# Will this change to a Trainium2 kernel pass its check?

The kernel runs 3 model parts in a row (loftr, citri, dsdec) on the 8 cores of one Trainium2 chip. It is written with Tile and Bass and kept as a source tree under src/, which a build step joins into one file. The check builds it, runs it in the instruction-level simulator with the race detector on, and compares the outputs with a reference. The source before the change passes.

## The change

~~~diff
--- a/src/citri/down.py
+++ b/src/citri/down.py
@@ -3,7 +3,7 @@
 from src.citri.plan import WDOWN
 from src.common import stream
 from src.common.gemm import block, product
-from src.common.ops import AF, OP, spread
+from src.common.ops import AF, OP
 W, BANK = 14, 5
 def begin(k, n):
     a = k.a
@@ -43,15 +43,6 @@
         nc.scalar.wait_ge(k.pe, n.pe + i + 1)
         nc.scalar.activation(out=a.psend[:, o, :], in_=out, func=AF.Identity, bias=a.vc2[:, at:at + 1]).then_inc(k.act, 1)
     return n._replace(pe=n.pe + len(blocks), act=n.act + len(blocks))
-def rest(k, n):
-    pool, a = k.nc.gpsimd, k.a
-    pool.wait_ge(k.dve, n.dve)
-    pool.wait_ge(k.pair.parts, HALF)
-    pool.tensor_tensor(a.yT[:], a.precv[:], spread(a.gl[:, 2, :], 2, 128), OP.mult).then_inc(k.pool, 1)
-    pool.wait_ge(k.pool, n.pool + 1)
-    z = a.yT[:].rearrange("p (h b) t -> p h b t", h=2)
-    pool.tensor_tensor(z, z, spread(a.y0o[:], 1, 2), OP.add).then_inc(k.pool, 1)
-    return n._replace(pool=n.pool + 2)
 def own(k, n, blocks):
     for o in blocks:
         ins = product(k, k.a.f32(6 + o // 4)[:, o % 4 * 128:o % 4 * 128 + 128], ((block(k.a.wdown, i, o), k.a.hid2[:, i, 0, 0:128]) for i in range(8)))
@@ -59,11 +50,20 @@
             ins.then_inc(k.pe, 1)
             n = n._replace(pe=n.pe + 1)
     return n
-def gated(k, n, pe, pool):
+def scaled(k, n, pe):
+    for o in range(8):
+        k.nc.scalar.wait_ge(k.pe, pe - 1 + o // 4)
+        k.nc.scalar.mul(k.a.yT[:, o, :], k.a.f32(6 + o // 4)[:, o % 4 * 128:o % 4 * 128 + 128], k.a.gl[:, 2, o:o + 1]).then_inc(k.act, 1)
+    return n._replace(act=n.act + 8)
+def gated(k, n, act):
     nc, a = k.nc, k.a
-    nc.vector.wait_ge(k.pool, pool)
+    nc.vector.wait_ge(k.pair.parts, HALF)
     for o in range(8):
-        nc.vector.wait_ge(k.pe, pe - 1 + o // 4)
-        nc.vector.scalar_tensor_tensor(a.y1T[:, o, :], a.f32(6 + o // 4)[:, o % 4 * 128:o % 4 * 128 + 128], a.gl[:, 2, o:o + 1], a.yT[:, o, :], OP.mult, OP.add).then_inc(k.dve, 1)
-    return n._replace(dve=n.dve + 8)
+        nc.vector.scalar_tensor_tensor(a.y1T[:, o, :], a.precv[:, o, :], a.gl[:, 2, o:o + 1], a.y0o[:, o % 4, :], OP.mult, OP.add).then_inc(k.dve, 1)
+    nc.vector.wait_ge(k.act, act)
+    for h in range(2):
+        s = slice(4 * h, 4 * h + 4)
+        nc.vector.wait_ge(k.dve, n.dve + 4 * h + 4)
+        nc.vector.tensor_tensor(a.y1T[:, s, :], a.y1T[:, s, :], a.yT[:, s, :], OP.add).then_inc(k.dve, 1)
+    return n._replace(dve=n.dve + 10)
 
--- a/src/citri/load.py
+++ b/src/citri/load.py
@@ -10,6 +10,7 @@
 def taps(k, n):
     k.nc.tensor.wait_ge(k.small.taps, 16)
     k.nc.tensor.wait_ge(k.act, n.act)
+    k.nc.tensor.wait_ge(k.dve, n.dve)
     return consts.turn(k, n, k.a.vr2, 88, 7, k.a.vc2[:, 0:88])
 def columns(k, n):
     k.nc.tensor.wait_ge(k.small.citri, 112)
--- a/src/citri/out.py
+++ b/src/citri/out.py
@@ -1,7 +1,7 @@
 def turn(k, n, dve, mark):
     nc, a = k.nc, k.a
     for b in range(8):
-        nc.tensor.wait_ge(k.dve, dve - 7 + b)
+        nc.tensor.wait_ge(k.dve, dve - 1 + b // 4)
         ins = nc.tensor.transpose(a.bf(6)[:, b * 128:b * 128 + 128], a.y1T[:, b, :], a.ident[:])
     ins.then_inc(k.pe, 1)
     nc.scalar.wait_ge(k.pe, n.pe + 1)
--- a/src/citri/plan.py
+++ b/src/citri/plan.py
@@ -1,8 +1,8 @@
-WUP, WDOWN, WSQ, WEX = 4, 6, 7, 8
+WUP, WDOWN, WSQ, WEX = 11, 13, 14, 15
 DENSE = (
-    "ones10 vc2 diag wup wdown wsq wex vr3 vc3 csb cs turn ub mu2 c2 c2q rs3 gb2 hid2 pat wq3 qs qpad whose "
+    "ones10 vc2 diag wup wdown wsq wex vr3 vc3 csb cs turn ub mu2 c2 c2q rs3 gb2 hid2 pat wq3 rot lat2 lat3 lat4 lat5 latT2 qs qpad whose "
 )
 PAIR = (
-    "ident brow pat y0o gb2 h3p psend vc2 wup wdown wsq ysb wgate wupg wuk wukT wkv lat0 lat1 lat2 lat3 lat4 lat5 rot latT0 latT1 "
+    "ident brow pat y0o gb2 h3p psend vc2 wdown wsq ysb wuk wukT wkv lat3 lat4 lat5 latT3 latT4 latT5 "
 )
 
--- a/src/common/arena.py
+++ b/src/common/arena.py
@@ -47,18 +47,18 @@
 ]
 W1 = [("wk", [128, 4, 512], BF), ("wv", [128, 4, 512], BF), ("wq", [128, 4, 512], BF), ("wo", [128, 4, 512], BF)]
 W1B = [("wdown", [128, 8, 1024], BF)]
+W1C = [("wupg", [128, 16, 384], BF)]
 W2 = [("wmup", [128, 4, 1024], BF), ("wmdown", [128, 8, 512], BF)]
 W2B = [("wgate", [128, 16, 384], BF), ("hidall", [128, 8, 144], BF), ("fall", [128, 8, 96], BF)]
 W3 = [("wup", [128, 8, 1024], BF)]
 W3B = [(f"wuv{b}", [128, 2048], BF) for b in range(4)]
-W4 = [("wupg", [128, 16, 384], BF)]
+W4 = [(f"latT{b}", [128, 4, 512], BF) for b in range(3)]
 DIAG = [("diag", [128, 8, 11, 128], BF)]
-DIAGB = [(f"latT{b}", [128, 4, 512], BF) for b in range(6)]
-OWN = [("wq3", [128, 16, 384], BF), ("wsq", [128, 8, 128], BF), ("wex", [128, 1024], BF), *((f"lat{b}", [128, 4, 512], BF) for b in range(6)),
+DIAGB = [("wq3", [128, 16, 384], BF), ("wo3", [128, 16, 256], BF)]
+DIAGC = [("wdown3", [128, 24, 256], BF)]
+OWN = [*((f"latT{b}", [128, 4, 512], BF) for b in range(3, 6)), ("wsq", [128, 8, 128], BF), ("wex", [128, 1024], BF), *((f"lat{b}", [128, 4, 512], BF) for b in range(6)),
        ("rot", [128, 6, 4, 64], BF),
        ("wkv", [128, 16, 72], BF), ("wuk", [128, 4, 2, 128], BF), ("wukT", [128, 2, 512], BF)]
-LATE = [("wdown3", [128, 24, 256], BF)]
-LATE2 = [("wo3", [128, 16, 256], BF)]
 def plan():
     spots, marks = {}, {}
     def put(mark, base, items, room=None):
@@ -75,15 +75,16 @@
     put("act3b", c, ACT3B, 12832)
     e = put("w1", d, W1)
     put("w1b", d, W1B, e - d)
+    put("w1c", d, W1C, e - d)
     f = put("w2", e, W2)
     put("w2b", e, W2B, f - e)
     h = put("w3", f, W3)
     put("w3b", f, W3B, h - f)
     f = put("w4", h, W4)
-    g = max(put("diag", f, DIAG), put("diagb", f, DIAGB))
+    g = put("diag", f, DIAG)
+    put("diagb", f, DIAGB, g - f)
+    put("diagc", f, DIAGC, 12288)
     put("own", g, OWN)
-    put("late", g, LATE, 12288)
-    put("late2", spots["rot"][0], LATE2, 9472)
     return spots, marks
 class Arena:
     def __init__(self, nc):
--- a/src/common/exchange.py
+++ b/src/common/exchange.py
@@ -1,7 +1,9 @@
 from src.common.cores import CHIP_ARMS, engines, target
 EVERY = [list(range(8))]
-def broadcast(tc, *moves):
+def broadcast(tc, *moves, before=None):
     with tc.collective(replica_groups=EVERY, shared_outs=[dst for dst, _, _ in moves], sems=len(moves)) as cc:
+        if before:
+            before()
         incs = [cc.remote_dma_broadcast_einops(dst, src, remote_sem=recv, **pattern) for (dst, src, pattern), recv in zip(moves, cc.sems)]
         for (dst, _, _), recv, inc in zip(moves, cc.sems, incs):
             cc.wait_inc(recv, inc, acquire=[dst])
--- a/src/dsdec/cache.py
+++ b/src/dsdec/cache.py
@@ -13,7 +13,7 @@
         for h in range(2):
             k.nc.tensor.wait_ge(*((k.dve, dve) if h else (k.act, act)))
             if h == 0:
-                stream.wait(k.nc.tensor, k, LAT + first + i)
+                stream.wait(k.nc.tensor, k, LAT[first + i])
             cols = [slice(128 * (2 * h + c), 128 * (2 * h + c) + 128) for c in range(2)]
             transposes.turn(k, pair[h], ((k.a.lat[first + i][:, j, cols[c]], c * 512 + j * 128) for c in range(2) for j in range(4))).then_inc(k.pe, 1)
     return n._replace(pe=n.pe + 2 * len(banks))
--- a/src/dsdec/load.py
+++ b/src/dsdec/load.py
@@ -4,18 +4,17 @@
     return tile[:, :, 0:352], k.ins["dsdec_w_" + name].rearrange("(b p) c -> p b c", p=128), ()
 def values(k, b):
     return k.a.wuv[b][:], k.ins["dsdec_w_uv"].rearrange("(b p) h e -> p b (h e)", p=128)[:, b], ()
-def second(k):
-    a, ins = k.a, k.ins
-    return [(a.wq3[:], ins["dsdec_w_q"].rearrange("(b p) c -> p b c", p=128), ()), (a.wuk[:], ins["dsdec_w_uk"].rearrange("(b p) h e -> p b h e", p=128), ()),
-            *(cache(k, b) for b in range(2))]
-def rest(k):
-    return [*(cache(k, b) for b in range(2, 6)), (k.a.rot[:], k.ins["dsdec_rot_past"].rearrange("b (p j) c -> p b j c", p=128), ())]
+def keys(k):
+    return k.a.wuk[:], k.ins["dsdec_w_uk"].rearrange("(b p) h e -> p b h e", p=128), ()
+def second(k, conv):
+    return [(k.a.wq3[:], k.ins["dsdec_w_q"].rearrange("(b p) c -> p b c", p=128), ((k.pe, conv),)),
+            (k.a.rot[:], k.ins["dsdec_rot_past"].rearrange("b (p j) c -> p b j c", p=128), ())]
 def latent(k):
     k.nc.sync.dma_start(out=k.a.wkv[:], in_=k.ins["dsdec_w_kv"].rearrange("(b p) c -> p b c", p=128)).then_inc(k.small.latent, 16)
 def third(k):
-    return [columns_of(k, k.a.wgate, "gate"), columns_of(k, k.a.wupg, "up")]
+    return [*(values(k, b) for b in range(4)), columns_of(k, k.a.wgate, "gate")]
 def fourth(k):
-    return [*(values(k, b) for b in range(4)), (k.a.wo3[:], k.ins["dsdec_w_o"].rearrange("(b p) c -> p b c", p=128), ())]
+    return [(k.a.wo3[:], k.ins["dsdec_w_o"].rearrange("(b p) c -> p b c", p=128), ()), columns_of(k, k.a.wupg, "up")]
 def sixth(k):
     w = k.ins["dsdec_w_down"].rearrange("(r i) c -> i r c", r=8)
     t = k.a.wdown3[:].rearrange("p (r o) c -> p r o c", o=3)
--- a/src/dsdec/plan.py
+++ b/src/dsdec/plan.py
@@ -1,11 +1,10 @@
-WQ, WUK, LAT, ROT, WGATE, WUP, WUV, WO, WDOWN = 9, 10, 11, 17, 18, 19, 20, 24, 25
+LAT, WUK, WQ, ROT, WUV, WGATE, WO, WUP, WDOWN = (1, 2, 3, 5, 6, 7), 8, 16, 17, 18, 22, 23, 24, 25
 GATE = (
-    "ident eps e2r sq sqb vc2 gl wex x3f x3 x3q xg vc3 r3 r3c ones10 wq3 wkv qn qr turn wukT rot rotT lat2 lat3 lat4 lat5 latT2 latT3 latT4 latT5 wgate wupg "
-    "wdown hid2 precv yT y0o y1T "
+    "ident eps e2r sq sqb vc2 gl wex x3f x3 x3q xg vc3 r3 r3c ones10 wq3 wkv qn qr turn wukT rot rotT wuv0 wuv1 wuv2 wuv3 wgate wdown hid2 precv yT y0o y1T "
 )
 ATTEND = (
     "ones5 ident eps qall qpad kvall latn lsq gc krt turn latT0 latT1 latT2 latT3 latT4 latT5 rotT newT P smx dg PT whose pn PTn lat0 lat1 lat2 lat3 lat4 lat5 ctxT wuv0 wuv1 wuv2 "
-    "wuv3 wo3 fall "
+    "wuv3 wo3 wupg fall "
 )
 PROJECT = (
     "ones5 wo3 mixall "
--- a/src/dsdec/query.py
+++ b/src/dsdec/query.py
@@ -57,7 +57,7 @@
     nc.vector.wait_ge(k.pe, n.pe + 2)
     nc.vector.tensor_copy(qs[0:64, 8:10], a.f32(0)[0:64, 0:96].rearrange("p (i s b) -> p i s b", i=2, s=8)).then_inc(mark, 1)
     return n._replace(pe=n.pe + 2)
-def scatter(k):
+def scatter(k, before):
     exchange.broadcast(k.tc, (k.a.kvall[:], k.a.kvs[:], dict(rearrange="R (S b) c -> S b R c")),
-                       (k.a.qall[:].rearrange("p r i b -> p r (i b)"), k.a.qs[:].rearrange("p s i b -> p (s i b)"), dict(rearrange="R p (S f) -> S p R f")))
+                       (k.a.qall[:].rearrange("p r i b -> p r (i b)"), k.a.qs[:].rearrange("p s i b -> p (s i b)"), dict(rearrange="R p (S f) -> S p R f")), before=before)
 
--- a/src/dsdec/vectors.py
+++ b/src/dsdec/vectors.py
@@ -35,8 +35,7 @@
         for i in range(3):
             k.nc.vector.memset(a.whose[32 * i:32 * i + 32, t, 3 * t + i:3 * t + i + 1], 1.0).then_inc(k.dve, 1)
     return n._replace(dve=n.dve + 7, pool=n.pool + 2)
-def pads(k, n):
-    for t in (k.a.wgate, k.a.wupg):
-        k.nc.gpsimd.memset(t[:, :, 352:384], 0.0).then_inc(k.pool, 1)
-    return n._replace(pool=n.pool + 2)
+def pad(k, n, w):
+    k.nc.gpsimd.memset(w[:, :, 352:384], 0.0).then_inc(k.pool, 1)
+    return n._replace(pool=n.pool + 1)
 
--- a/src/loftr/load.py
+++ b/src/loftr/load.py
@@ -1,6 +1,7 @@
 import concourse.bass as bass
 from src.citri import load as citri
 from src.common import consts, stream
+from src.dsdec import load as cache
 from src.dsdec import vectors as dsdec
 from src.loftr.plan import WQ
 def weights(k, *names):
@@ -28,7 +29,7 @@
     bias(sp, k.small.loftr, 3, "b_o")
     consts.rows(sp, k.small.loftr, a.vr1b, [ins["loftr_" + v] for v in ("g_m", "b_m", "b_mup", "b_mdown")])
     sp.wait_ge(k.small.values, 32)
-    stream.run(k, WQ, weights(k, "w_q", "w_o"))
+    stream.run(k, WQ, [*weights(k, "w_q"), *(cache.cache(k, b) for b in range(2))])
     citri.vectors(k)
     dsdec.vectors(k)
 def columns(k, n):
--- a/src/loftr/plan.py
+++ b/src/loftr/plan.py
@@ -1,7 +1,7 @@
-WQ, WO, WMUP, WMDOWN = range(4)
+WQ, WO, WMUP, WMDOWN = 0, 4, 9, 10
 STATE = (
-    "ident ones5 ones10 ones11 e0 eps edge x vr1 vr1b brow vc1 xh st1 mv1 rs1 hT neg ek kk vv qT sn sd wk wv wq wo vr2 vr2b vc2 gl vr3 "
-    "gc csb "
+    "ident ones5 ones10 ones11 e0 eps edge x vr1 vr1b brow vc1 xh st1 mv1 rs1 hT neg ek kk vv qT sn sd wk wv wq vr2 vr2b vc2 gl vr3 "
+    "gc csb lat0 lat1 latT0 latT1 "
 )
 DENSE = (
     "ident e0 eps edge sall sn sd qT neg mixT x brow wo x1b ones5 mu1 c1 c1q rs2 h2 gb1 vc1 wmup hid1 wmdown y0c y0o "
--- a/src/schedule.py
+++ b/src/schedule.py
@@ -28,23 +28,28 @@
         n = kv.activate(k, n, p.pe)
         n = kv.state(k, n, k.mark.state)
         n = query.project(k, n)
+        n = cache.latents(k, n, 0, ((2, 3, 0), (6, 7, 0)))
         n = load2.taps(k, n)
         n = load2.columns(k, n)
         n = load.columns(k, n)
         n = consts.means(k, n)
         n = state.blank(k, n)
-        consts.warm(k, 3, 24)
         close(k, n, "state")
     return n
 def second(k, n):
     a = k.a
-    with section(k, "dense", "0123", plan1.DENSE + plan2.DENSE, ("h3", 1, "h3 wuk lat0 lat1", "4567"), ("y0r", 3, "y0r")):
+    with section(k, "dense", "0123", plan1.DENSE + plan2.DENSE, ("h3", 1, "h3 wuk", "4567"), ("y0r", 3, "y0r")):
         stream.behind(k, 1)
         n = vectors.columns(k, n)
         n = mlp.bias(k, n)
         n = norm2.bias(k, n)
         n = conv.diagonals(k, n, range(8))
         n = down.begin(k, n)
+        stream.run(k, plan3.LAT[2], [load3.cache(k, 2)])
+        stream.run(k, plan1.WO, load.weights(k, "w_o"))
+        stream.run(k, plan3.LAT[3], [*(load3.cache(k, b) for b in range(3, 6)), load3.keys(k)])
+        n = cache.latents(k, n, 2, ((1, 6, 0),))
+        consts.warm(k, 5, 16)
         n = state.total(k, n)
         n = query.mix(k, n)
         n = o = oproj.run(k, n)
@@ -62,18 +67,17 @@
         k.nc.vector.wait_ge(k.dve, n.dve)
         k.nc.vector.nop().then_inc(k.mark.h3, 1)
         n = u = up.run(k, n, True)
-        stream.run(k, plan3.WQ, load3.second(k))
+        stream.run(k, plan3.WQ, load3.second(k, c))
         close(k, n, "dense")
     k.tc.no_sync_barrier()
     return n, [u.act - 3 + b for b in range(4)]
 def half(k, n, free):
-    with section(k, "pair", "0123", plan2.PAIR, ("gate", 3, "e2s hid2", "4567")):
+    with section(k, "pair", "0123", plan2.PAIR, ("gate", 3, "e2s hid2 wup wgate", "4567")):
         stream.behind(k, 2)
         load3.latent(k)
-        stream.run(k, plan3.LAT + 2, load3.rest(k))
-        n = vectors.pads(k, n)
+        n = vectors.pad(k, n, k.a.wgate)
         n = cache.keys(k, n, 4)
-        n = cache.latents(k, n, 0, ((6, 7, 0), (6, 7, 1)))
+        n = cache.latents(k, n, 3, ((6, 7, 0), (5, 4, 0), (6, 7, 1)))
         before = n.act
         n = up.run(k, n, False, free, down.rows(k, n, before))
         n = n._replace(pe=n.pe + 1)
@@ -88,32 +92,28 @@
     a = k.a
     with section(k, "gate", "01234567", plan3.GATE, ("kvs", 1, "kvs"), ("qs", 2, "qs"), ("y1r", 1, "y1r")):
         stream.behind(k, 3)
-        stream.run(k, plan3.WGATE, load3.third(k))
+        stream.run(k, plan3.WUV, load3.third(k))
         n = down.own(k, n, range(6))
         n = gate.excite(k, n)
-        pool = down.rest(k, n).pool
         n = w = down.own(k, n, range(6, 8))
         n = gate.forward(k, n)
         n = f = query3.norm(k, n)
-        n = q = query3.project(k, n, f, k.mark.kvs)
+        n = h = down.scaled(k, n, w.pe)
+        n = query3.project(k, n, f, k.mark.kvs)
         n = query3.absorb(k, n, k.mark.qs)
         k.nc.tensor.wait_ge(k.mark.qs, 2)
-        n = g = down.gated(k, n._replace(pool=pool), w.pe, pool)
-        n = r = cache.rotary(k, n, (1, 2, 3))
-        n = s = cache.latents(k, n, 2, ((4, 5, 0),))
-        spots = ((0, 1, 0, r.dve - 1), (2, 3, r.act, r.dve))
-        before = n.pe
-        n = cache.copied(k, cache.turned(k, n, 3, spots), 3, spots, before)
-        n = cache.latents(k, n, 5, ((4, 5, 0),))
+        n = g = down.gated(k, n, h.act)
+        n = cache.rotary(k, n, (1, 2, 3))
         n = out2.turn(k, n, g.dve, k.mark.y1r)
         close(k, n, "gate")
     return n
 def fourth(k, n):
     with section(k, "attend", "0123456", plan3.ATTEND, ("mixs", 1, "mixs")):
         stream.behind(k, 4)
-        stream.run(k, plan3.WUV, load3.fourth(k))
+        stream.run(k, plan3.WO, load3.fourth(k))
         n = p = scores.pack(k, n)
         n = final.blank(k, n)
+        n = vectors.pad(k, n, k.a.wupg)
         k.nc.tensor.wait_ge(k.act, p.act)
         k.nc.tensor.wait_ge(k.dve, p.dve)
         n = u = scores.past(k, n, 0, range(5))
@@ -153,8 +153,9 @@
     gate.gather(k)
     stream.release(k)
     pair.parts(k, n)
-    n = third(k, n)
-    query3.scatter(k)
+    got = []
+    query3.scatter(k, lambda: got.append(third(k, n)))
+    (n,) = got
     stream.release(k)
     with solo(k, "rows1", k.y1[:, :], a.y1r[:]):
         rows.send(k, out2.places(k, k.y1), k.far.y1, k.sent.y1)
~~~

## Review

The diff reshuffles the offsets in src/common/arena.py: wupg moves under w1c, latT0 to latT2 to w4, wq3 and wo3 into diagb, wdown3 into diagc. Which sizes, bases and room checks does plan() in that file give to these tiles, and which earlier tiles lie on the same bytes?

~~~text
$ cat -n src/common/arena.py | sed -n '1,80p'
1	from src.common.ops import BF, F32
2	BASE, END = 16640, 229344
3	BANKS = 8
4	def lay(base, *items):
5	    out = {}
6	    for name, shape, dtype in items:
7	        size = 4 if dtype == F32 else 2
8	        for n in shape[1:]:
9	            size *= n
10	        out[name] = (base, shape, dtype)
11	        base += -(-size // 32) * 32
12	    return out, base
13	CONST = [
14	    ("ident", [128, 128], BF), ("ones5", [128, 128], BF), ("ones10", [128, 128], BF), ("ones11", [128, 128], BF),
15	    ("e0", [128, 182], BF), ("edge", [128, 4], F32), ("eps", [128, 4], F32), ("brow", [128, 4, 512], BF),
16	    ("vr1", [8, 128], BF), ("vr1b", [20, 128], BF), ("vc1", [128, 28], F32), ("vr2", [88, 128], BF), ("vr2b", [57, 128], BF), ("vc2", [128, 145], F32),
17	    ("vr3", [32, 128], BF), ("vc3", [128, 32], F32), ("turn", [64, 64], BF), ("gc", [6, 512], BF),
18	    ("whose", [96, 2, 6], BF), ("cs", [64, 2], F32), ("csb", [64, 2], BF),
19	]
20	ACT1 = [
21	    ("x", [128, 2, 512], BF), ("xh", [128, 2, 512], BF), ("st1", [128, 2, 6], F32), ("mv1", [128, 2, 2], F32), ("rs1", [128, 2], F32),
22	    ("hT", [128, 4, 182], BF), ("neg", [128, 2, 512], F32), ("ek", [128, 2, 512], BF), ("kk", [128, 2, 512], BF), ("vv", [128, 2, 4, 129], BF),
23	    ("ssend", [128, 4, 65], BF), ("sall", [128, 8, 260], BF), ("sn", [128, 4, 128], BF), ("sd", [128, 4, 128], BF),
24	    ("qT", [128, 4, 182], BF), ("mixT", [128, 4, 182], BF), ("x1b", [128, 4, 182], BF), ("c1", [128, 4, 182], BF), ("c1q", [128, 4, 182], BF),
25	    ("mu1", [128, 182], F32), ("rs2", [128, 182], F32), ("h2", [128, 4, 183], BF), ("gb1", [128, 8], F32), ("hid1", [128, 8, 182], BF),
26	]
27	KEEP = [("y0c", [128, 4, 182], BF), ("y0o", [128, 4, 128], BF), ("y0r", [128, 2, 512], BF)]
28	ACT2 = [
29	    ("ub", [128, 8, 128], BF), ("c2", [128, 8, 128], BF), ("c2q", [128, 8, 128], BF), ("mu2", [128, 128], F32), ("rs3", [128, 128], F32),
30	    ("h3", [128, 8, 129], BF), ("gb2", [128, 8], F32), ("h3p", [128, 8, 129], BF),
31	    ("hid2", [128, 8, 2, 132], BF), ("pat", [128, 14], BF), ("precv", [128, 8, 128], BF), ("yT", [128, 8, 128], BF), ("ysb", [128, 8], BF),
32	    ("e2s", [128, 121], BF), ("e2r", [128, 8, 121], BF), ("sq", [128, 4], F32), ("sqb", [128, 1], BF), ("gl", [128, 3, 8], F32),
33	    ("y1T", [128, 8, 128], BF), ("y1r", [128, 1024], BF),
34	]
35	ACT3 = [
36	    ("x3f", [128, 8, 48], F32), ("x3", [128, 8, 48], BF), ("x3q", [128, 8, 48], BF), ("xg", [128, 16, 48], BF), ("r3", [128, 48], F32), ("r3c", [48, 1], F32),
37	    ("qn", [128, 2, 48], BF), ("qr", [64, 2, 48], BF), ("qs", [128, 8, 10, 6], BF), ("qall", [128, 8, 10, 6], BF), ("qpad", [128, 5, 6, 32], BF),
38	    ("kvs", [48, 72], BF), ("kvall", [6, 8, 72], BF), ("latn", [6, 576], BF), ("lsq", [6, 4], F32), ("krt", [64, 6], BF),
39	    ("newT", [128, 5, 6], BF), ("P", [96, 2, 512], BF), ("smx", [96, 2, 8], F32), ("dg", [96, 2, 96], BF), ("PT", [128, 2, 4, 96], BF), ("pn", [96, 2, 6], BF), ("PTn", [6, 2, 96], BF), ("ctxT", [128, 4, 96], BF),
40	    ("y2T", [128, 16, 48], BF), *((f"y2r{q}", [48, 512], BF) for q in range(4)), ("rotT", [64, 6, 512], BF),
41	]
42	PSEND = [("psend", [128, 8, 128], BF)]
43	ACT3B = [
44	    ("mixs", [128, 16, 6], BF), ("mixall", [128, 8, 96], BF), ("os", [128, 2, 48], BF), ("oall", [128, 8, 96], BF),
45	    ("xn", [128, 16, 48], F32), ("xnq", [128, 16, 48], BF), ("xg2", [128, 16, 48], BF), ("r4", [128, 48], F32),
46	    ("gt", [128, 3, 48], F32), ("tt", [128, 3, 48], F32), ("ut", [128, 3, 48], F32), ("hid3", [128, 3, 48], BF), ("fs", [128, 96], BF),
47	]
48	W1 = [("wk", [128, 4, 512], BF), ("wv", [128, 4, 512], BF), ("wq", [128, 4, 512], BF), ("wo", [128, 4, 512], BF)]
49	W1B = [("wdown", [128, 8, 1024], BF)]
50	W2 = [("wmup", [128, 4, 1024], BF), ("wmdown", [128, 8, 512], BF)]
51	W2B = [("wgate", [128, 16, 384], BF), ("hidall", [128, 8, 144], BF), ("fall", [128, 8, 96], BF)]
52	W3 = [("wup", [128, 8, 1024], BF)]
53	W3B = [(f"wuv{b}", [128, 2048], BF) for b in range(4)]
54	W4 = [("wupg", [128, 16, 384], BF)]
55	DIAG = [("diag", [128, 8, 11, 128], BF)]
56	DIAGB = [(f"latT{b}", [128, 4, 512], BF) for b in range(6)]
57	OWN = [("wq3", [128, 16, 384], BF), ("wsq", [128, 8, 128], BF), ("wex", [128, 1024], BF), *((f"lat{b}", [128, 4, 512], BF) for b in range(6)),
58	       ("rot", [128, 6, 4, 64], BF),
59	       ("wkv", [128, 16, 72], BF), ("wuk", [128, 4, 2, 128], BF), ("wukT", [128, 2, 512], BF)]
60	LATE = [("wdown3", [128, 24, 256], BF)]
61	LATE2 = [("wo3", [128, 16, 256], BF)]
62	def plan():
63	    spots, marks = {}, {}
64	    def put(mark, base, items, room=None):
65	        got, end = lay(base, *items)
66	        assert room is None or end <= base + room, (mark, end - base, room)
67	        spots.update(got)
68	        marks[mark] = end
69	        return end
70	    a = put("const", BASE, CONST)
71	    b = max(put("act1", a, ACT1), put("act3", a, ACT3))
72	    c = put("keep", b, KEEP)
73	    d = put("act2", c, ACT2)
74	    put("psend", spots["c2"][0], PSEND, 2048)
75	    put("act3b", c, ACT3B, 12832)
76	    e = put("w1", d, W1)
77	    put("w1b", d, W1B, e - d)
78	    f = put("w2", e, W2)
79	    put("w2b", e, W2B, f - e)
80	    h = put("w3", f, W3)
~~~

Lines 48 to 61 give the sizes; the base arguments after line 80 lie outside this listing, but the second arena.py hunk of the diff prints them. The diff puts wq3 and wo3 over diag and wupg over wk, wv, wq and wdown. In src/schedule.py, in what order do sections, stream.run calls and their counts stand around those tiles?

~~~text
$ cat -n src/schedule.py | sed -n '1,80p'
1	from src.citri import conv, down, gate, pair, up
2	from src.citri import load as load2
3	from src.citri import norm as norm2
4	from src.citri import out as out2
5	from src.citri import plan as plan2
6	from src.common import consts, rows, stream
7	from src.common.kernel import START
8	from src.common.sections import close, section, solo
9	from src.dsdec import cache, context, final, latent, scores, vectors, weights
10	from src.dsdec import down as down3
11	from src.dsdec import load as load3
12	from src.dsdec import mlp as mlp3
13	from src.dsdec import oproj as oproj3
14	from src.dsdec import plan as plan3
15	from src.dsdec import query as query3
16	from src.loftr import kv, load, mlp, norm, oproj, out, query, state
17	from src.loftr import plan as plan1
18	def first(k):
19	    with section(k, "state", "01234567", plan1.STATE, ("state", 4, "ssend")):
20	        load.start(k)
21	        n = consts.fixed(k, START)
22	        k.nc.tensor.wait_ge(k.dve, 1)
23	        consts.warm(k, 3, 60)
24	        n, ready = norm.run(k, n)
25	        n = p = kv.project(k, n, ready)
26	        consts.warm(k, 5, 12)
27	        n = kv.counts(k, n)
28	        n = kv.activate(k, n, p.pe)
29	        n = kv.state(k, n, k.mark.state)
30	        n = query.project(k, n)
31	        n = load2.taps(k, n)
32	        n = load2.columns(k, n)
33	        n = load.columns(k, n)
34	        n = consts.means(k, n)
35	        n = state.blank(k, n)
36	        consts.warm(k, 3, 24)
37	        close(k, n, "state")
38	    return n
39	def second(k, n):
40	    a = k.a
41	    with section(k, "dense", "0123", plan1.DENSE + plan2.DENSE, ("h3", 1, "h3 wuk lat0 lat1", "4567"), ("y0r", 3, "y0r")):
42	        stream.behind(k, 1)
43	        n = vectors.columns(k, n)
44	        n = mlp.bias(k, n)
45	        n = norm2.bias(k, n)
46	        n = conv.diagonals(k, n, range(8))
47	        n = down.begin(k, n)
48	        n = state.total(k, n)
49	        n = query.mix(k, n)
50	        n = o = oproj.run(k, n)
51	        n = mlp.norm(k, n)
52	        n = mlp.up(k, n)
53	        n = vectors.turn(k, n)
54	        n = mlp.down(k, n)
55	        stream.run(k, plan1.WMUP, load.weights(k, "w_mup", "w_mdown"))
56	        stream.run(k, plan2.WUP, load2.second(k, o.pe))
57	        n, ready = conv.edges(k, n)
58	        n = conv.run(k, n, ready, lambda n: out.copy(k, out.turn(k, n), n.pe + 1, k.mark.y0r))
59	        c = n.pe
60	        n = vectors.blank(k, n)
61	        n = norm2.run(k, n, c)
62	        k.nc.vector.wait_ge(k.dve, n.dve)
63	        k.nc.vector.nop().then_inc(k.mark.h3, 1)
64	        n = u = up.run(k, n, True)
65	        stream.run(k, plan3.WQ, load3.second(k))
66	        close(k, n, "dense")
67	    k.tc.no_sync_barrier()
68	    return n, [u.act - 3 + b for b in range(4)]
69	def half(k, n, free):
70	    with section(k, "pair", "0123", plan2.PAIR, ("gate", 3, "e2s hid2", "4567")):
71	        stream.behind(k, 2)
72	        load3.latent(k)
73	        stream.run(k, plan3.LAT + 2, load3.rest(k))
74	        n = vectors.pads(k, n)
75	        n = cache.keys(k, n, 4)
76	        n = cache.latents(k, n, 0, ((6, 7, 0), (6, 7, 1)))
77	        before = n.act
78	        n = up.run(k, n, False, free, down.rows(k, n, before))
79	        n = n._replace(pe=n.pe + 1)
80	        n = gate.sums(k, n, k.mark.gate)
~~~

The diff also moves third() into the broadcast of src/dsdec/query.py and changes the resource lists of the pair, gate and attend sections. Which calls follow in half, third, fourth and the run at the end of src/schedule.py, and in which order?

~~~text
$ cat -n src/schedule.py | sed -n '80,159p'
80	        n = gate.sums(k, n, k.mark.gate)
81	        m, act = n, n.act
82	        n = down.partial(k, n, range(1), act)
83	        n = gate.squeeze(k, n, k.mark.gate)
84	        n = down.partial(k, n, range(1, 8), act)
85	        close(k, n, "pair")
86	    return n
87	def third(k, n):
88	    a = k.a
89	    with section(k, "gate", "01234567", plan3.GATE, ("kvs", 1, "kvs"), ("qs", 2, "qs"), ("y1r", 1, "y1r")):
90	        stream.behind(k, 3)
91	        stream.run(k, plan3.WGATE, load3.third(k))
92	        n = down.own(k, n, range(6))
93	        n = gate.excite(k, n)
94	        pool = down.rest(k, n).pool
95	        n = w = down.own(k, n, range(6, 8))
96	        n = gate.forward(k, n)
97	        n = f = query3.norm(k, n)
98	        n = q = query3.project(k, n, f, k.mark.kvs)
99	        n = query3.absorb(k, n, k.mark.qs)
100	        k.nc.tensor.wait_ge(k.mark.qs, 2)
101	        n = g = down.gated(k, n._replace(pool=pool), w.pe, pool)
102	        n = r = cache.rotary(k, n, (1, 2, 3))
103	        n = s = cache.latents(k, n, 2, ((4, 5, 0),))
104	        spots = ((0, 1, 0, r.dve - 1), (2, 3, r.act, r.dve))
105	        before = n.pe
106	        n = cache.copied(k, cache.turned(k, n, 3, spots), 3, spots, before)
107	        n = cache.latents(k, n, 5, ((4, 5, 0),))
108	        n = out2.turn(k, n, g.dve, k.mark.y1r)
109	        close(k, n, "gate")
110	    return n
111	def fourth(k, n):
112	    with section(k, "attend", "0123456", plan3.ATTEND, ("mixs", 1, "mixs")):
113	        stream.behind(k, 4)
114	        stream.run(k, plan3.WUV, load3.fourth(k))
115	        n = p = scores.pack(k, n)
116	        n = final.blank(k, n)
117	        k.nc.tensor.wait_ge(k.act, p.act)
118	        k.nc.tensor.wait_ge(k.dve, p.dve)
119	        n = u = scores.past(k, n, 0, range(5))
120	        n = latent.norm(k, n)
121	        n = scores.past(k, n, 1, range(2))
122	        n = latent.rotary(k, n)
123	        n = m = weights.maximum(k, n, 0, u.pe)
124	        n = v = scores.past(k, n, 1, range(2, 5))
125	        n = w = scores.new(k, n._replace(dve=m.dve - 2))._replace(dve=m.dve)
126	        n = e = weights.powers(k, n, 0, m.dve)
127	        n = q = weights.late(k, n, 0, w.pe, m.dve)
128	        n = x = weights.maximum(k, n, 1, v.pe)
129	        n = f = weights.factors(k, n, 0, q.act)
130	        n = weights.powers(k, n, 1, x.dve)
131	        n = z = weights.late(k, n, 1, w.pe, x.dve)
132	        n = weights.turn(k, n, 0, f.dve)
133	        n = g = weights.factors(k, n, 1, z.act)
134	        n = weights.turn(k, n, 1, g.dve)
135	        n = context.context(k, n)
136	        n = context.mix(k, n, k.mark.mixs)
137	        consts.warm(k, 3, 24)
138	        close(k, n, "attend")
139	    return n
140	def run(k):
141	    a = k.a
142	    n = first(k)
143	    state.gather(k)
144	    stream.release(k)
145	    n, free = second(k, n)
146	    with solo(k, "rows0", k.y0[:, :], a.y0r[:]):
147	        rows.send(k, out.places(k, k.y0), k.far.y0, k.sent.y0)
148	        k.nc.gpsimd.nop().then_inc(k.mark.rows0, 1)
149	    k.tc.no_sync_barrier()
150	    pair.norm(k)
151	    stream.release(k)
152	    n = half(k, n, free)
153	    gate.gather(k)
154	    stream.release(k)
155	    pair.parts(k, n)
156	    n = third(k, n)
157	    query3.scatter(k)
158	    stream.release(k)
159	    with solo(k, "rows1", k.y1[:, :], a.y1r[:]):
~~~

Old order: stream order and stages are clear, third() ran before scatter(), cache.latents(k, n, 0) after vectors.pads in half. Open hazards so far: prefetches in second() lying over live tiles, the stream semaphore counts LAT[...], and banks shared by cache.latents at the new places. How do run, wait, behind and release in src/common/stream.py order loads?

~~~text
$ cat -n src/common/stream.py | sed -n '1,70p'
1	from src.common.kernel import RING
2	def run(k, first, loads):
3	    sp = k.nc.sync
4	    for i, (out, src, credits) in enumerate(loads, first):
5	        if i >= RING:
6	            sp.wait_ge(k.ring[i % RING], 16 * (i // RING))
7	        for sem, value in credits:
8	            sp.wait_ge(sem, value)
9	        sp.dma_start(out=out, in_=src).then_inc(k.ring[i % RING], 16)
10	def landed(k, i):
11	    return k.ring[i % RING], 16 * (i // RING + 1)
12	def wait(engine, k, i):
13	    engine.wait_ge(*landed(k, i))
14	def release(k):
15	    k.tc.no_sync_barrier()
16	    k.nc.gpsimd.nop().then_inc(k.go, 1)
17	    k.tc.no_sync_barrier()
18	def behind(k, i):
19	    k.nc.sync.wait_ge(k.go, i)
~~~

stream.run waits for the earlier use of a ring slot and each credit before dma_start; within run only credits guard the destination, beside the wait for go that behind gives SP, and cache loads carry an empty one. The diff changes the cache.latents calls and their banks; the call cache.keys(k, n, 4) in half stays as it was. Which banks, waits and counts do keys, turned, copied, latents and rotary in src/dsdec/cache.py use?

~~~text
$ cat -n src/dsdec/cache.py | sed -n '1,60p'
1	from src.common import stream
2	from src.dsdec.plan import LAT, ROT, WUK
3	from src.common import transposes
4	def keys(k, n, bank):
5	    nc, a = k.nc, k.a
6	    stream.wait(nc.tensor, k, WUK)
7	    transposes.turn(k, bank, ((a.wuk[:, c, h, :], h * 512 + c * 128) for h in range(2) for c in range(4))).then_inc(k.pe, 1)
8	    nc.vector.wait_ge(k.pe, n.pe + 1)
9	    nc.vector.tensor_copy(a.wukT[:].rearrange("p h c -> p (h c)"), a.bf(bank)).then_inc(k.dve, 1)
10	    return n._replace(pe=n.pe + 1, dve=n.dve + 1)
11	def turned(k, n, first, banks):
12	    for i, (*pair, act, dve) in enumerate(banks):
13	        for h in range(2):
14	            k.nc.tensor.wait_ge(*((k.dve, dve) if h else (k.act, act)))
15	            if h == 0:
16	                stream.wait(k.nc.tensor, k, LAT + first + i)
17	            cols = [slice(128 * (2 * h + c), 128 * (2 * h + c) + 128) for c in range(2)]
18	            transposes.turn(k, pair[h], ((k.a.lat[first + i][:, j, cols[c]], c * 512 + j * 128) for c in range(2) for j in range(4))).then_inc(k.pe, 1)
19	    return n._replace(pe=n.pe + 2 * len(banks))
20	def copied(k, n, first, banks, pe):
21	    nc = k.nc
22	    for i, (*pair, _, _) in enumerate(banks):
23	        for h, (engine, copy, sem) in enumerate(((nc.scalar, nc.scalar.copy, k.act), (nc.vector, nc.vector.tensor_copy, k.dve))):
24	            engine.wait_ge(k.pe, pe + 2 * i + h + 1)
25	            copy(k.a.latT[first + i][:, 2 * h:2 * h + 2, :].rearrange("p c s -> p (c s)"), k.a.bf(pair[h])).then_inc(sem, 1)
26	    return n._replace(act=n.act + len(banks), dve=n.dve + len(banks))
27	def latents(k, n, first, banks):
28	    banks = [(x, y, n.act + left, n.dve + left) for x, y, left in banks]
29	    return copied(k, turned(k, n, first, banks), first, banks, n.pe)
30	def rotary(k, n, banks):
31	    nc, a = k.nc, k.a
32	    stream.wait(nc.tensor, k, ROT)
33	    for i in range(3):
34	        bank = a.bf(banks[i])
35	        transposes.turn(k, banks[i], ((a.rot[:, 2 * i + b, j, :], b * 512 + j * 128) for b in range(2) for j in range(4))).then_inc(k.pe, 1)
36	        engine, copy, sem = ((nc.scalar, nc.scalar.copy, k.act) if i == 1 else (nc.vector, nc.vector.tensor_copy, k.dve))
37	        engine.wait_ge(k.pe, n.pe + i + 1)
38	        copy(a.rotT[:, 2 * i:2 * i + 2, :].rearrange("p b s -> p (b s)"), bank[0:64, :]).then_inc(sem, 1)
39	    return n._replace(pe=n.pe + 3, act=n.act + 1, dve=n.dve + 2)
~~~

latents: ACT copies bank x and DVE bank y; PE waits for n.act and n.dve plus left. The half hunk adds pair (5, 4), and the down.py hunk shows BANK = 5. What do begin, rows and partial in src/citri/down.py put in bank 5, and after which waits?

~~~text
$ cat -n src/citri/down.py | sed -n '1,70p'
1	from src.citri.config import NEXT, SUM, VEC
2	from src.citri.pair import HALF
3	from src.citri.plan import WDOWN
4	from src.common import stream
5	from src.common.gemm import block, product
6	from src.common.ops import AF, OP, spread
7	W, BANK = 14, 5
8	def begin(k, n):
9	    a = k.a
10	    k.nc.gpsimd.memset(a.pat[:, 0:6], 1.0).then_inc(k.pool, 1)
11	    k.nc.gpsimd.memset(a.pat[:, 6:7], 128.0).then_inc(k.pool, 1)
12	    k.nc.gpsimd.memset(a.pat[:, 7:14], 0.0).then_inc(k.pool, 1)
13	    k.nc.sync.dma_start(out=a.brow[0:1, 0:2, :].rearrange("o i c -> o (i c)"), in_=k.ins["citri_b_down0"].rearrange("(o c) -> o c", o=1)).then_inc(k.small.bdown, 16)
14	    return n._replace(pool=n.pool + 3)
15	def rows(k, n, act):
16	    nc, a = k.nc, k.a
17	    out = [a.f32(BANK)[:, o * W:o * W + W] for o in range(8)]
18	    def piece(i):
19	        nc.tensor.wait_ge(k.act, act + i + 1)
20	        for o in range(8):
21	            ins = nc.tensor.matmul(out[o], block(a.wdown, i, o), a.hid2[:, i, :, NEXT.start:SUM + 1:2], start=False, stop=i == 7, skip_group_check=True)
22	        return ins
23	    def between(o):
24	        if o == 0:
25	            stream.wait(nc.tensor, k, WDOWN)
26	            nc.tensor.wait_ge(k.small.bdown, 16)
27	            for i in range(8):
28	                nc.tensor.matmul(out[i], a.brow[:, i // 4, i % 4 * 128:i % 4 * 128 + 128], a.pat[:], start=i == 0, stop=False, skip_group_check=True)
29	        elif o > 1:
30	            piece(o - 2)
31	        if o == 7:
32	            piece(6)
33	            piece(7).then_inc(k.pe, 1)
34	    return between
35	def partial(k, n, blocks, act):
36	    nc, a = k.nc, k.a
37	    for i, o in enumerate(blocks):
38	        out = a.f32(o % 4)[:, 0:128]
39	        if o >= 4:
40	            nc.tensor.wait_ge(k.act, act + o - 3)
41	        product(k, out, ((block(a.wdown, i, o), a.hid2[:, i, 1, 0:128]) for i in range(8))).then_inc(k.pe, 1)
42	        at = VEC["b_down"] + o
43	        nc.scalar.wait_ge(k.pe, n.pe + i + 1)
44	        nc.scalar.activation(out=a.psend[:, o, :], in_=out, func=AF.Identity, bias=a.vc2[:, at:at + 1]).then_inc(k.act, 1)
45	    return n._replace(pe=n.pe + len(blocks), act=n.act + len(blocks))
46	def rest(k, n):
47	    pool, a = k.nc.gpsimd, k.a
48	    pool.wait_ge(k.dve, n.dve)
49	    pool.wait_ge(k.pair.parts, HALF)
50	    pool.tensor_tensor(a.yT[:], a.precv[:], spread(a.gl[:, 2, :], 2, 128), OP.mult).then_inc(k.pool, 1)
51	    pool.wait_ge(k.pool, n.pool + 1)
52	    z = a.yT[:].rearrange("p (h b) t -> p h b t", h=2)
53	    pool.tensor_tensor(z, z, spread(a.y0o[:], 1, 2), OP.add).then_inc(k.pool, 1)
54	    return n._replace(pool=n.pool + 2)
55	def own(k, n, blocks):
56	    for o in blocks:
57	        ins = product(k, k.a.f32(6 + o // 4)[:, o % 4 * 128:o % 4 * 128 + 128], ((block(k.a.wdown, i, o), k.a.hid2[:, i, 0, 0:128]) for i in range(8)))
58	        if o % 4 == 3:
59	            ins.then_inc(k.pe, 1)
60	            n = n._replace(pe=n.pe + 1)
61	    return n
62	def gated(k, n, pe, pool):
63	    nc, a = k.nc, k.a
64	    nc.vector.wait_ge(k.pool, pool)
65	    for o in range(8):
66	        nc.vector.wait_ge(k.pe, pe - 1 + o // 4)
67	        nc.vector.scalar_tensor_tensor(a.y1T[:, o, :], a.f32(6 + o // 4)[:, o % 4 * 128:o % 4 * 128 + 128], a.gl[:, 2, o:o + 1], a.yT[:, o, :], OP.mult, OP.add).then_inc(k.dve, 1)
68	    return n._replace(dve=n.dve + 8)
~~~

rows writes bank 5 in between(0) with start set, where its own waits are WDOWN and small.bdown; in half the second latents pair reads bank 5 on ACT, and the third pair waits for n.act + 1, its first copy. Does src/citri/up.py make PE wait for that second copy, or for banks 4, 6 and 7, before between(0)?

~~~text
$ cat -n src/citri/up.py | sed -n '1,40p'
1	from src.citri.config import ORDER, SUM, VEC
2	from src.citri.pair import HALF
3	from src.citri.plan import WUP
4	from src.common import stream
5	from src.common.gemm import block, product
6	from src.common.ops import AF, OP
7	def run(k, n, own, free=(), between=None):
8	    nc, a = k.nc, k.a
9	    x, j, width = (a.h3, 0, 129) if own else (a.h3p, 1, 128)
10	    if not own:
11	        nc.tensor.wait_ge(k.pair.h3, HALF)
12	    for o in range(8):
13	        out = a.f32(o % 4)
14	        if o >= 4 or not own:
15	            nc.tensor.wait_ge(k.act, n.act + o - 3 if o >= 4 else free[o])
16	        ready = [[(k.dve, n.dve - 7 + i), stream.landed(k, WUP + b // 4)] if own and o == 0 else [] for i, b in enumerate(ORDER)]
17	        product(k, out[:, 0:width], ((block(a.wup, b, o), x[:, i, 0:width], *ready[i]) for i, b in enumerate(ORDER))).then_inc(k.pe, 1)
18	        if own:
19	            at = VEC["b_up"] + o
20	            nc.vector.wait_ge(k.pe, n.pe + o + 1)
21	            nc.vector.tensor_tensor(a.gb2[:, o:o + 1], out[:, 128:129], a.vc2[:, at:at + 1], OP.add).then_inc(k.dve, 1)
22	            nc.scalar.wait_ge(k.dve, n.dve + o + 1)
23	        nc.scalar.wait_ge(k.pe, n.pe + o + 1)
24	        with nc.allow_low_precision(reason="sums of 128 positions as operands of PE"):
25	            nc.scalar.activation(out=a.hid2[:, o, j, 0:128], in_=out[:, 0:128], func=AF.Gelu_apprx_tanh, bias=a.gb2[:, o:o + 1],
26	                                 accum_out=a.hid2[:, o, j, SUM:SUM + 1]).then_inc(k.act, 1)
27	        if between:
28	            between(o)
29	    return n._replace(pe=n.pe + 8, act=n.act + 8, dve=n.dve + (8 if own else 0))
~~~

up.run with own False waits for pair.h3 and free before block 0, and itself for n.act + 1 at o = 4, so these lines show no wait for the ACT copy from bank 5 before between(0). How do section, close and solo in src/common/sections.py order engines, and could they hold between two instructions of one section?

~~~text
$ cat -n src/common/sections.py | sed -n '1,60p'
1	CLOSERS = 4
2	def section(k, name, banks, names, *ready):
3	    done = {(getattr(k.fin, name), CLOSERS): k.a.pick(names, banks)} | {(getattr(k.mark, m), value): k.a.pick(*what) for m, value, *what in ready}
4	    return k.tc.tile_critical(name=name, done=done)
5	def solo(k, mark, *tensors):
6	    return k.tc.tile_critical(name=mark, done={(getattr(k.mark, mark), 1): list(tensors)})
7	def close(k, n, name):
8	    for engine, sem, count in ((k.nc.tensor, k.pe, n.pe), (k.nc.scalar, k.act, n.act), (k.nc.vector, k.dve, n.dve), (k.nc.gpsimd, k.pool, n.pool)):
9	        engine.wait_ge(sem, count)
10	        engine.nop().then_inc(getattr(k.fin, name), 1)
~~~

sections.py wraps each section in one tile_critical and waits for the closing counts only in close, so it adds no order between two instructions of one section. The diff emits third() inside tc.collective, and the bank 5 conflict needs the detector's rule. What do the libraries say of critical sections nested in collectives, and which file holds the race detector?

~~~text
$ grep -rnE 'def tile_critical|def collective|nested|[Ii]nside (a )?(tile_critical|collective|critical)|_in_critical|happens.before|vector clock' lib/concourse
(library or docs, not printed)
~~~

The grep pointed to lib/concourse/tile.py, where collective starts at 2266 and line 2284 asserts only against a collective inside a collective; no line named the race detector. What may stand between entering the collective and its first transfer, according to lines 2266 to 2345?

~~~text
$ cat -n lib/concourse/tile.py | sed -n '2266,2345p'
(library or docs, not printed)
~~~

tile.py 2284 forbids a collective inside a collective, and lines 2302 to 2315 yield to the body ahead of the deallocation with no further assertion there; a critical section in it likely passes. Bank 5 remains: PE writes after an ACT read with no wait. What do the pages say the race detector flags, and does it cover PSUM reads followed by writes?

~~~text
$ grep -rnE '[Rr]ace detector|race condition|data race|[Ss]emaphore race' docs
(library or docs, not printed)
~~~

docs/trainium-docs/memories/02-psum.md, at line 206, says that the detector judges by bank and quadrant and reports unordered accesses of two engines. One way out remains: pair.h3, on which PE waits before block 0. Who increments pair.h3, and do product and transposes.turn add waits?

~~~text
$ grep -rnE 'pair\.h3|pair\.parts|far\.h3|sent\.h3|def (f32|bf|turn|product|block|norm|parts|warm)\(|psum|wait_ge\(k\.act' src
src/citri/down.py:19:        nc.tensor.wait_ge(k.act, act + i + 1)
src/citri/down.py:40:            nc.tensor.wait_ge(k.act, act + o - 3)
src/citri/down.py:49:    pool.wait_ge(k.pair.parts, HALF)
src/citri/norm.py:12:    nc.tensor.wait_ge(k.act, n.act)
src/citri/norm.py:23:    k.nc.vector.wait_ge(k.act, n.act)
src/citri/gate.py:39:    nc.tensor.wait_ge(k.act, n.act + 1)
src/citri/gate.py:48:    nc.vector.wait_ge(k.act, n.act + 2)
src/citri/conv.py:37:def parts(a, i):
src/citri/up.py:11:        nc.tensor.wait_ge(k.pair.h3, HALF)
src/citri/up.py:15:            nc.tensor.wait_ge(k.act, n.act + o - 3 if o >= 4 else free[o])
src/citri/load.py:12:    k.nc.tensor.wait_ge(k.act, n.act)
src/citri/load.py:17:    k.nc.scalar.wait_ge(k.act, n.act)
src/citri/out.py:1:def turn(k, n, dve, mark):
src/citri/pair.py:4:def norm(k):
src/citri/pair.py:6:        exchange.to_partner(k, ((k.mark.h3, 1),), k.a.h3p[:], k.a.h3[:], k.pair.h3, k.pair.credit)
src/citri/pair.py:9:def parts(k, n):
src/citri/pair.py:11:        exchange.to_partner(k, ((k.pair.credit, HALF), (k.act, n.act)), k.a.precv[:], k.a.psend[:], k.pair.parts)
src/schedule.py:117:        k.nc.tensor.wait_ge(k.act, p.act)
src/schedule.py:155:    pair.parts(k, n)
src/common/arena.py:97:        self.bank = [nc.alloc_psum_tensor(f"bank{i}", [128, 512], F32) for i in range(BANKS)]
src/common/arena.py:100:    def f32(self, i):
src/common/arena.py:102:    def bf(self, i):
src/common/gemm.py:1:def product(k, out, pieces, start=True, stop=True, shared=False):
src/common/gemm.py:8:def block(w, i, o, size=128):
src/common/consts.py:22:def warm(k, bank, count):
src/common/consts.py:41:def turn(k, n, rows, count, bank, out):
src/common/transposes.py:1:def turn(k, bank, pieces):
src/common/softmax.py:25:    nc.vector.wait_ge(k.act, act)
src/common/norms.py:12:    nc.vector.wait_ge(k.act, n.act)
src/common/norms.py:25:    nc.scalar.wait_ge(k.act, n.act + 1)
src/common/norms.py:30:    nc.vector.wait_ge(k.act, n.act)
src/loftr/norm.py:14:    nc.scalar.wait_ge(k.act, n.act + 1)
src/loftr/norm.py:19:    nc.vector.wait_ge(k.act, act)
src/loftr/norm.py:51:    nc.scalar.wait_ge(k.act, g.act)
src/loftr/norm.py:52:    nc.vector.wait_ge(k.act, g.act)
src/loftr/query.py:22:        nc.vector.wait_ge(k.act, n.act + h + 1)
src/loftr/query.py:31:                nc.tensor.wait_ge(k.act, n.act - 1 + i)
src/loftr/query.py:39:        nc.scalar.wait_ge(k.act, n.act + 2 * h + 1)
src/loftr/query.py:42:        nc.vector.wait_ge(k.act, n.act + 2 * h + 2)
src/loftr/kv.py:28:        nc.vector.wait_ge(k.act, n.act + t + 1)
(63 lines in all)
~~~

The grep shows pair.h3 handed to exchange.to_partner in src/citri/pair.py line 6, in norm, which src/schedule.py calls at line 150, before half at 152. Its h3 transfer waits for mark.h3. The bodies of product and transposes.turn were not printed. For bank 5, the remaining question is whether the check reports the unordered accesses.

## Verdict

1. In half, cache.latents now takes (6,7,0), (5,4,0), (6,7,1). Per src/dsdec/cache.py lines 20 to 26, ACT copies the first bank of each pair, so its second copy reads bank 5. The old list used banks 6 and 7.
2. The next PE user of bank 5 is down.rows: BANK = 5, and between(0) (down.py 24 to 28) writes it with no waits of its own but WDOWN and small.bdown.
3. With a as the act count before latents, the copies raise act to a+1, a+2 (bank 5), a+3. The third pair makes PE wait for a+1. Block 0 in up.py waits for pair.h3 and free[0], an act count from the second section. Lines 15 and 27 put the later act wait, at o = 4, after between(0). The WAR pair on bank 5 is therefore unordered.
4. pair.h3 comes from the exchange in norm, called before half, so it likely cannot cover a copy in half. sections.py adds no wait between these two instructions; those of close stand at the end of the section. The PSUM page (02-psum.md 206) says the detector reports unordered accesses by two engines to the same bank and quadrant.
5. Bank 4 is closed: the second pair waits for n.dve, which includes the copy of cache.keys.
6. The load indices rise in the order of issue by the diff. third() inside the collective meets no assertion at tile.py 2284; a refusal or hang there, the banks of the other moved latents, and the overlays of wq3, wo3 and wupg remain open, weighed as less likely.

Forecast: data race.

## The check

~~~text
tile_stack_loftr_citri_dsdec.py: 49 modules, 1617 lines
E   concourse.bass_interp.WorkerRaceCondition: Worker process crashed during simulation: 8 (exit code 1)
E   Worker 8 raised bass_rust.PsumBankConflict: PSUM bank conflict (core 7): PE WRITE(bank5) and the earlier Activation READ(bank5) both use PSUM bank 5, partitions 0-31, and nothing orders them: the earlier instruction is Activation instruction #75 and engine PE is only synchronized with Activation instructions through #74. Two engines may not access one 2048-byte PSUM bank within the same 32-partition quadrant at the same time, reads included and whether or not their bytes overlap (here partitions 0-127 on Activation and 0-127 on PE): the bank is one single-ported RAM per partition and the hardware does not arbitrate. On trn2 the NEFF runs to completion and NRT reports TRAINIUM_NC_ERROR_TYPE_PSUM_COLLISION (NRT_EXEC_COMPLETED_WITH_ERR, code 1004), a colliding read can return corrupted data and a colliding Activation or DVE write is mostly dropped; measured for every pairing of a PE write, an Activation read or write and a DVE read or write in one block, clean across quadrants and across banks. Order the two with a semaphore wait, or put them on different banks. (neuron-cc's schedul
E   Prior Instruction I-2576 : ACT TensorCopy wait:S[at_pe]>=58 out=[dt.bfloat16@timed_kernel/latT4_230_set:[[2048, 128], [1, 1024]]] in=[dt.bfloat16@bank5_set:[[1024, 128], [1, 1024]]]  update:S[at_act]++1 layer=timed_kernel
E   Current Instruction I-2597 :  PE Matmult wait:S[small_bdown]>=16 out=[dt.float32@bank5_set:[[512, 128], [1, 14]]] in=[dt.bfloat16@timed_kernel/pat_181_set:[[14, 128], [1, 14]], dt.bfloat16@timed_kernel/brow_101_set:[[2048, 128], [1, 128]]] start_tensor_calc=True stop_tensor_calc=False tile_size=(128, 128) tile_position=(0, 0)  layer=timed_kernel
E   Prior READ AP: PhysicalAccessPattern(ap=[[1024, 128], [1, 1024]], offset=0, dtype=dt.bfloat16, dynamic_ap_info=None, memref='bank5', memsetref='bank5_set', shape_register=None, bass_ap=None)
E   Current WRITE AP: PhysicalAccessPattern(ap=[[512, 128], [1, 14]], offset=0, dtype=dt.float32, dynamic_ap_info=None, memref='bank5', memsetref='bank5_set', shape_register=None, bass_ap=None)
E   Prior Instruction Traceback:
E     File "test_sim_stack_loftr_citri_dsdec.py", line 1161, in test_tile_stack_loftr_citri_dsdec
E       _rtest()
E     File "test_sim_stack_loftr_citri_dsdec.py", line 867, in test_tile_stack_loftr_citri_dsdec
E       _ret = tile_stack_loftr_citri_dsdec_kernel(tc, ins, outs)
E     File "src/main.py:9, in tile_stack_loftr_citri_dsdec_kernel
E       schedule__run(common_kernel__Kernel(tc, ins, outs))
E     File "src/schedule.py:152, in schedule__run
E       n = schedule__half(k, n, free)
E     File "src/schedule.py:80, in schedule__half
E       n = dsdec_cache__latents(k, n, 3, ((6, 7, 0), (5, 4, 0), (6, 7, 1)))
E     File "src/dsdec/cache.py:29, in dsdec_cache__latents
E       return dsdec_cache__copied(k, dsdec_cache__turned(k, n, first, banks), first, banks, n.pe)
E     File "src/dsdec/cache.py:25, in dsdec_cache__copied
E       copy(k.a.latT[first + i][:, 2 * h:2 * h + 2, :].rearrange("p c s -> p (c s)"), k.a.bf(pair[h])).then_inc(sem, 1)
E   Current Instruction Traceback:
E     File "test_sim_stack_loftr_citri_dsdec.py", line 1161, in test_tile_stack_loftr_citri_dsdec
E       _rtest()
E     File "test_sim_stack_loftr_citri_dsdec.py", line 867, in test_tile_stack_loftr_citri_dsdec
E       _ret = tile_stack_loftr_citri_dsdec_kernel(tc, ins, outs)
E     File "src/main.py:9, in tile_stack_loftr_citri_dsdec_kernel
E       schedule__run(common_kernel__Kernel(tc, ins, outs))
E     File "src/schedule.py:152, in schedule__run
E       n = schedule__half(k, n, free)
E     File "src/schedule.py:82, in schedule__half
E       n = citri_up__run(k, n, False, free, citri_down__rows(k, n, before))
E     File "src/citri/up.py:28, in citri_up__run
E       between(o)
E     File "src/citri/down.py:28, in between
E       nc.tensor.matmul(out[i], a.brow[:, i // 4, i % 4 * 128:i % 4 * 128 + 128], a.pat[:], start=i == 0, stop=False, skip_group_check=True)
1 failed
~~~

## Finding the cause

The output showed that the detector reports bank 5: PE is ordered with Activation through #74 and the copy is #75. The ACT copies from bank 6 are covered by the act wait of up.run at o = 4; whether PE waits for the DVE copies from banks 4 and 7 before a later write is open, and the grep hit in src/citri/gate.py at line 39 leads here. Which banks do sums, squeeze and excite write, and behind which waits?

~~~text
$ cat -n src/citri/gate.py | sed -n '1,80p'
1	from src.citri.config import NEXT, VEC
2	from src.citri.down import BANK, W
3	from src.citri.plan import WEX, WSQ
4	from src.common import exchange, stream
5	from src.common.ops import AF, AX, OP, spread
6	from src.common.gemm import product
7	ROWS, X, SQ = slice(0, 96), slice(96, 120), 120
8	def sums(k, n, mark):
9	    nc, a = k.nc, k.a
10	    y = a.f32(BANK)[:, 0:8 * W].rearrange("p (b j c) -> p b j c", b=8, j=2)
11	    nc.gpsimd.wait_ge(k.pool, n.pool)
12	    nc.gpsimd.tensor_copy(a.e2s[:, X].rearrange("p (b c) -> p b c", b=4), a.y0o[:, :, NEXT]).then_inc(mark, 1)
13	    nc.vector.wait_ge(k.pe, n.pe)
14	    with nc.allow_low_precision(reason="sums of all positions as operands of PE"):
15	        nc.vector.tensor_reduce(a.ysb[:], y[:, :, :, 6], AX.X, OP.add).then_inc(k.dve, 1)
16	    nc.vector.tensor_copy(a.e2s[:, ROWS].rearrange("p (b j c) -> p b j c", b=8, j=2), y[:, :, :, 0:6]).then_inc(mark, 1)
17	    return n._replace(dve=n.dve + 1)
18	def squeeze(k, n, mark):
19	    nc, a = k.nc, k.a
20	    stream.wait(nc.tensor, k, WSQ)
21	    nc.tensor.wait_ge(k.dve, n.dve)
22	    out = a.f32(4)[:, 0:1]
23	    product(k, out, ((a.wsq[:, i, :], a.ysb[:, i:i + 1]) for i in range(8))).then_inc(k.pe, 1)
24	    nc.vector.wait_ge(k.pe, n.pe + 1)
25	    nc.vector.tensor_copy(a.e2s[:, SQ:SQ + 1], out).then_inc(mark, 1)
26	    return n._replace(pe=n.pe + 1)
27	def gather(k):
28	    exchange.broadcast(k.tc, (k.a.e2r[:], k.a.e2s[:], exchange.GATHER))
29	def excite(k, n):
30	    nc, a = k.nc, k.a
31	    nc.vector.tensor_reduce(a.sq[:, 0:1], a.e2r[:, :, SQ], AX.X, OP.add).then_inc(k.dve, 1)
32	    nc.scalar.wait_ge(k.dve, n.dve + 1)
33	    nc.scalar.activation(out=a.sqb[:], in_=a.sq[:, 0:1], func=AF.Relu, scale=1 / 1024, bias=a.vc2[:, VEC["b_sq"]:VEC["b_sq"] + 1]).then_inc(k.act, 1)
34	    parts = a.e2r[:, :, ROWS].rearrange("p (q h) (b j c) -> p h j b q c", h=2, b=8, j=2)
35	    for h in range(2):
36	        out = a.x3f[:].rearrange("p b (q h c) -> p h b q c", q=4, h=2)[:, h]
37	        nc.vector.tensor_tensor(out, parts[:, h, 0], parts[:, 1 - h, 1], OP.add).then_inc(k.dve, 1)
38	    stream.wait(nc.tensor, k, WEX)
39	    nc.tensor.wait_ge(k.act, n.act + 1)
40	    for o in range(8):
41	        ins = nc.tensor.matmul(a.f32(4)[:, o:o + 1], a.wex[:, o * 128:o * 128 + 128], a.sqb[:], start=True, stop=True)
42	    ins.then_inc(k.pe, 1)
43	    nc.vector.wait_ge(k.pe, n.pe + 1)
44	    nc.vector.tensor_tensor(a.gl[:, 1, :], a.f32(4)[:, 0:8], a.vc2[:, VEC["b_ex"]:VEC["b_ex"] + 8], OP.add).then_inc(k.dve, 1)
45	    nc.scalar.wait_ge(k.dve, n.dve + 4)
46	    nc.scalar.activation(out=a.gl[:, 1, :], in_=a.gl[:, 1, :], func=AF.Tanh, scale=0.5).then_inc(k.act, 1)
47	    nc.scalar.preload_act_table_set("natural_log_exp_and_others")
48	    nc.vector.wait_ge(k.act, n.act + 2)
49	    nc.vector.scalar_tensor_tensor(a.gl[:, 2, :], a.gl[:, 1, :], 1.0, a.gl[:, 0, :], OP.add, OP.mult).then_inc(k.dve, 1)
50	    return n._replace(pe=n.pe + 1, act=n.act + 2, dve=n.dve + 5)
51	def forward(k, n):
52	    nc, a = k.nc, k.a
53	    x = a.e2r[:, :, X].rearrange("p r (b c) -> p b r c", b=4)
54	    t = a.x3f[:].rearrange("p b (r c) -> p b r c", r=8)
55	    out = a.x3[:].rearrange("p b (r c) -> p b r c", r=8)
56	    nc.vector.wait_ge(k.dve, n.dve)
57	    nc.vector.tensor_tensor(a.x3f[:], a.x3f[:], spread(a.gl[:, 2, :], 2, 48), OP.mult).then_inc(k.dve, 1)
58	    nc.vector.wait_ge(k.dve, n.dve + 1)
59	    for h in range(2):
60	        nc.vector.tensor_tensor(out[:, 4 * h:4 * h + 4], t[:, 4 * h:4 * h + 4], x, OP.add).then_inc(k.dve, 1)
61	    return n._replace(dve=n.dve + 3)
~~~

In gate.py squeeze waits for n.dve before bank 4, and n.dve covers the DVE copies, so a wait for the ACT copy is what half lacks. The diff adds scaled(), where ACT reads gl[:, 2] from line 49 behind a pe wait alone. Do norm and project in src/dsdec/query.py make ACT wait for DVE first?

~~~text
$ cat -n src/dsdec/query.py | sed -n '1,66p'
1	from src.common import exchange, stream
2	from src.common.ops import AF, OP, spread
3	from src.dsdec.config import VEC
4	from src.dsdec.plan import WQ
5	from src.common.gemm import product
6	def norm(k, n):
7	    nc, a = k.nc, k.a
8	    nc.scalar.wait_ge(k.dve, n.dve)
9	    nc.scalar.activation(out=a.x3q[:], in_=a.x3[:], func=AF.Square).then_inc(k.act, 1)
10	    nc.vector.wait_ge(k.dve, n.dve)
11	    for i in range(2):
12	        g = a.vc3[:, VEC["g_a"] + 8 * i:VEC["g_a"] + 8 * i + 8]
13	        nc.vector.tensor_tensor(a.xg[:, 8 * i:8 * i + 8, :], a.x3[:], spread(g, 2, 48), OP.mult).then_inc(k.dve, 1)
14	    nc.tensor.wait_ge(k.act, n.act + 1)
15	    product(k, a.f32(5)[:, 0:48], ((a.ones10[:], a.x3q[:, b, :]) for b in range(8))).then_inc(k.pe, 1)
16	    product(k, a.f32(0)[0:48, 0:1], ((a.x3q[:, b, :], a.ones10[:, 0:1]) for b in range(8))).then_inc(k.pe, 1)
17	    for i, (out, src, m) in enumerate(((a.r3[:], a.f32(5)[:, 0:48], 128), (a.r3c[:], a.f32(0)[0:48, 0:1], 48))):
18	        nc.scalar.wait_ge(k.pe, n.pe + i + 1)
19	        nc.scalar.activation(out=out, in_=src, func=AF.Ln, bias=a.eps[:m, 1:2]).then_inc(k.act, 1)
20	        nc.scalar.wait_ge(k.act, n.act + 2 * i + 2)
21	        nc.scalar.activation(out=out, in_=out, func=AF.Exp, scale=-0.5).then_inc(k.act, 1)
22	    return n._replace(pe=n.pe + 2, act=n.act + 5, dve=n.dve + 2)
23	def project(k, n, factor, mark):
24	    nc, a = k.nc, k.a
25	    q, r, kv = a.f32(1)[:, 0:96], a.f32(2)[0:64, 0:96], a.f32(3)[0:48, 0:72]
26	    stream.wait(nc.tensor, k, WQ)
27	    for out, at, m in ((q, 0, 128), (r, 128, 64)):
28	        for h in range(2):
29	            c = slice(h * 192 + at, h * 192 + at + m)
30	            ready = [[(k.dve, factor.dve - 1 + i // 8)] if i % 8 == 0 else [] for i in range(16)]
31	            ins = product(k, out[:, h * 48:h * 48 + 48], ((a.wq3[:, i, c], a.xg[:, i, :], *ready[i]) for i in range(16)))
32	        ins.then_inc(k.pe, 1)
33	    nc.tensor.wait_ge(k.small.latent, 16)
34	    product(k, kv, ((a.xg[:, i, :], a.wkv[:, i, :]) for i in range(16))).then_inc(k.pe, 1)
35	    nc.vector.wait_ge(k.act, factor.act - 2)
36	    for i, (out, src, m) in enumerate(((a.qn, q, 128), (a.qr, r, 64))):
37	        nc.vector.wait_ge(k.pe, n.pe + i + 1)
38	        nc.vector.tensor_tensor(out[:], src.rearrange("p (h t) -> p h t", h=2), spread(a.r3[0:m, :], 1, 2), OP.mult).then_inc(k.dve, 1)
39	    nc.scalar.wait_ge(k.act, factor.act)
40	    nc.scalar.wait_ge(k.pe, n.pe + 3)
41	    nc.scalar.activation(out=a.kvs[:], in_=kv, func=AF.Copy, scale=a.r3c[:, 0:1]).then_inc(mark, 1)
42	    return n._replace(pe=n.pe + 3, dve=n.dve + 2)
43	def absorb(k, n, mark):
44	    nc, a = k.nc, k.a
45	    nc.tensor.wait_ge(k.act, n.act)
46	    nc.tensor.wait_ge(k.dve, n.dve - 1)
47	    for c in range(4):
48	        for h in range(2):
49	            at = (2 * c + h) * 48
50	            ins = nc.tensor.matmul(a.f32(5)[:, at:at + 48], a.wukT[:, h, c * 128:c * 128 + 128], a.qn[:, h, :], start=True, stop=True)
51	    ins.then_inc(k.pe, 1)
52	    nc.tensor.wait_ge(k.dve, n.dve)
53	    nc.tensor.matmul(a.f32(0)[0:64, 0:96], a.turn[:], a.qr[:].rearrange("p h t -> p (h t)"), start=True, stop=True).then_inc(k.pe, 1)
54	    nc.scalar.wait_ge(k.pe, n.pe + 1)
55	    qs = a.qs[:].rearrange("p s i b -> p i s b")
56	    nc.scalar.copy(qs[:, 0:8], a.f32(5)[:, 0:384].rearrange("p (i s b) -> p i s b", i=8, s=8)).then_inc(mark, 1)
57	    nc.vector.wait_ge(k.pe, n.pe + 2)
58	    nc.vector.tensor_copy(qs[0:64, 8:10], a.f32(0)[0:64, 0:96].rearrange("p (i s b) -> p i s b", i=2, s=8)).then_inc(mark, 1)
59	    return n._replace(pe=n.pe + 2)
60	def scatter(k, before):
61	    exchange.broadcast(k.tc, (k.a.kvall[:], k.a.kvs[:], dict(rearrange="R (S b) c -> S b R c")),
62	                       (k.a.qall[:].rearrange("p r i b -> p r (i b)"), k.a.qs[:].rearrange("p s i b -> p (s i b)"), dict(rearrange="R p (S f) -> S p R f")), before=before)
~~~

norm makes ACT wait for n.dve at line 8, and scaled follows norm on ACT, so gl is covered there. The remaining cause is the unordered reuse of bank 5 in half. The patch adds the missing PE wait to rows in src/citri/down.py. Does the check pass with PE waiting for the copies issued ahead of rows?

The message names PsumBankConflict on bank 5: the Matmult of src/citri/down.py:28 writes it while the ACT TensorCopy into latT4 (src/dsdec/cache.py:25) may still read it. The change gave half the list ((6, 7, 0), (5, 4, 0), (6, 7, 1)), where ACT copies the first bank of each pair, so its second copy reads bank 5. The left value 1 makes PE wait for the first copy only, Activation #74; the bank 5 copy is #75. Block 0 of up.run waits for pair.h3 and an older act count in free, and between(0) for WDOWN and small.bdown, so the bias matmul can start before #75 ends. The pair (5, 4, 0) set this off. The argument act of rows is the act count after all three copies.

~~~diff
--- a/src/citri/down.py
+++ b/src/citri/down.py
@@ -24,6 +24,7 @@
         if o == 0:
             stream.wait(nc.tensor, k, WDOWN)
             nc.tensor.wait_ge(k.small.bdown, 16)
+            nc.tensor.wait_ge(k.act, act)
             for i in range(8):
                 nc.tensor.matmul(out[i], a.brow[:, i // 4, i % 4 * 128:i % 4 * 128 + 128], a.pat[:], start=i == 0, stop=False, skip_group_check=True)
         elif o > 1:
~~~

The bank 5 conflict should go away, because PE then waits for the ACT copies of latT3, latT4 and latT5 before the bias matmuls. ACT needs nothing from PE beyond transposes already issued, so no cycle is expected. The check likely passes.

~~~text
tile_stack_loftr_citri_dsdec.py: 49 modules, 1618 lines
Relative error of output 0 in the simulator: 2.717e-03
Relative error of output 1 in the simulator: 4.004e-03
Relative error of output 2 in the simulator: 4.575e-03
1 passed
~~~

## Why

In half, the change gives cache.latents the pairs (6, 7, 0), (5, 4, 0), (6, 7, 1), so the second ACT copy, into latT4, reads bank 5. The bias matmul in rows (src/citri/down.py:28) then writes bank 5. Of these copies, PE had waited for the first only: the check raised PsumBankConflict, with PE synchronized through Activation #74 and the bank 5 copy being #75. Adding a PE wait for act in between(0), a count that includes all three ACT copies, was the one edit, and the check then passed.

In these runs, the bias write to bank 5 failed when an ACT copy of cache.latents in half read that bank beyond PE's act waits, and held when those copies read other banks or PE first waited for their act count.

Read before the verdict: src/common/arena.py:1-80, src/schedule.py:1-80, src/schedule.py:80-159, src/common/stream.py:1-70, src/dsdec/cache.py:1-60, src/citri/down.py:1-70, src/citri/up.py:1-40, src/common/sections.py:1-60, lib/concourse/tile.py:2266-2345.
